# Will this change to a Trainium2 kernel pass its check?

The kernel runs 3 model parts in a row (pe, gru, lumina) on the 8 cores of one Trainium2 chip. It is written with Tile and Bass and kept as a source tree under src/, which a build step joins into one file. The check builds it, runs it in the instruction-level simulator with the race detector on, and compares the outputs with a reference. The source before the change passes.

## The change

~~~diff
--- a/src/lumina/attention.py
+++ b/src/lumina/attention.py
@@ -6,7 +6,6 @@
     nc, sb = k.nc, k.sb
     maxima, rows, probs, done = {}, {}, {}, {}
     turns[2].hold(k.pe)
-    k.pe.after(k.act, v)
     for h in range(HEADS):
         ps = sb.bank(BANKS_MAX[h])
         for t in range(TILES):
@@ -24,6 +23,7 @@
             inst = nc.tensor.matmul(ps[:, t * TOKENS : (t + 1) * TOKENS], lhsT=sb.l_ka[:, h, t * P : (t + 1) * P], rhs=sb.l_qa[:, h], start=True, stop=True)
         k.act.after(k.pe, k.pe.mark(inst))
         probs[h] = k.act.mark(nc.scalar.activation(out=sb.l_PT[:, h].rearrange("p t n -> p (t n)"), in_=ps, func=ACT.Exp, scale=SCALE))
+    k.pe.after(k.act, v)
     row(0)
     row(1)
     score(0)
--- a/src/lumina/enter.py
+++ b/src/lumina/enter.py
@@ -43,7 +43,7 @@
     return angles.spread(k, [(sb.l_angn[:, i], out[:, :].rearrange("p (c s b) -> p s c b", s=2, b=16)) for i, out in enumerate((sb.l_cosT, sb.l_sinT))])
 def blank_rows(k):
     k.pool.after(k.pool, k.pool.n)
-    k.pool.mark(k.nc.gpsimd.memset(k.sb.l_mix[64:128, 1], 0.0))
+    return k.pool.mark(k.nc.gpsimd.memset(k.sb.l_mix[64:128, 1], 0.0))
 def blank(k):
     nc, sb = k.nc, k.sb
     k.pool.after(k.pe, k.down_done)
--- a/src/lumina/plan.py
+++ b/src/lumina/plan.py
@@ -67,12 +67,4 @@
     ("l_y", V0 + 29696, (P, 12, 32), BF, "l_down", "end"),
     ("l_yn", V0 + 30464, (32, 1536), BF, "l_down", "end"),
 )
-AFTER_TRUNK = ("l_recv", "l_h2all", "l_rsall", "l_u", "l_bgu", "l_PT", "l_lnr", "l_rl", "l_m2", "l_send", "l_x2", "l_x2b", "l_c", "l_sq2", "l_rstd", "l_h2", "l_hid", "l_sg", "l_y", "l_yn", "g_yT")
-def trunk_use(rows):
-    return [row[0] for row in rows if row[0] not in AFTER_TRUNK]
-HEADS_USE = ("k_mats", "k_minus", "v_cols", "pe_x2", "pe_y0", "g_hT", "g_w_o", "g_b_o", "g_yT", "l_qa", "l_ka", "l_va", "l_m2", "l_PT", "l_lnr", "l_rl", "l_mix", "l_w_o", "l_send", "l_recv")
-END_USE = (
-    "k_mats", "k_eps", "v_cols", "w_dn_last", "pe_hid", "pe_x2", "pe_y0", "pe_y0n", "g_yT", "g_y1", "l_mod", "l_g2", "l_recv", "l_x2", "l_xT", "l_x2b", "l_c",
-    "l_sq2", "l_rstd", "l_h2", "l_h2all", "l_rsall", "l_w_gate", "l_w_up", "l_w_down", "l_sh2", "l_bgu", "l_u", "l_sg", "l_hid", "l_send", "l_y", "l_yn",
-)
 
--- a/src/schedule.py
+++ b/src/schedule.py
@@ -5,7 +5,7 @@
 from src.common.warm import warm
 from src.gru import layer as gru
 from src.gru.output import rows as rows_of
-from src.lumina import enter, fold, plan, project
+from src.lumina import enter, fold, project
 from src.lumina import layer as lumina
 from src.lumina import mlp as mlp_of_lumina
 from src.pe import layer as pe
@@ -17,7 +17,7 @@
     sb = k.sb
     y0, y0_last, y1 = Rows(k, "y0", 10, 768), Rows(k, "y0_last", 10, 256), Rows(k, "y1", 6, 768)
     y2 = [Rows(k, "y2a", 2, 768), Rows(k, "y2b", 2, 768)]
-    with passage(k, "trunk", plan.trunk_use(sb.rows), (), (y0, y1)):
+    with passage(k, "all", [row[0] for row in sb.rows], (y0, y1), (y0_last, *y2)):
         y, entry, angles = pe.run(k)
         angles.spread(k)
         ones, folded, y0_rows = enter.blank(k), fold.Fold(k), mlp.RowsOf(k, y, banks.of("rows0"))
@@ -37,29 +37,25 @@
         seventh.some(20)
         k.pe.after(k.act, narrow)
         project.seed(k, folded, (1,))
-        enter.blank_rows(k)
+        blanked = enter.blank_rows(k)
         k.x.arrived(k.pool, "nall")
         wide_rows, narrow_rows = (0, sb.pe_y0n[:, 0, 0:768], (k.act, wide)), (8, sb.pe_y0n[0:32, 1, 0:768], (k.act, narrow))
         k.x.to_first([y0.pieces(k, wide_rows, narrow_rows), y1.pieces(k, (4, sb.g_y1[0:32, 1], (k.act, last)))])
-        for out in (y0, y1):
-            out.sent(k)
         turns, v = project.run(k, folded, angles.mark, ones, seventh.some)
-    early = gru.Early(k, g)
-    with passage(k, "heads", plan.HEADS_USE):
+        early, shifted = gru.Early(k, g), []
+        k.pe.after(k.pool, blanked)
         lumina.weigh_heads(k, turns, v, early, lambda: mlp.output_chunk(k, y, 7, seventh.ps, seventh.mark))
-    shifted = []
-    sixth = mlp.LateChunk(k, 6, banks.of("down_late"), [(k.dve, k.dve.n)])
-    def send_early():
-        free = (k.act, k.act.n), (k.dve, k.dve.n)
-        mark = early.rows()
-        shifted.append(mlp_of_lumina.shift_columns(k, free))
-        sixth.some(16)
-        k.x.arrived(k.pool, "att1")
-        k.x.to_first([y1.pieces(k, (0, sb.g_y1[0:64, 0], mark))])
-    def send_rows(part, rows, *ready):
-        k.x.to_first([y2[part].pieces(k, (0, rows, *ready))])
-        y2[part].sent(k)
-    with passage(k, "end", plan.END_USE, (y0, y1), (y0_last, *y2)):
+        sixth = mlp.LateChunk(k, 6, banks.of("down_late"), [(k.dve, k.dve.n)])
+        def send_early():
+            free = (k.act, k.act.n), (k.dve, k.dve.n)
+            mark = early.rows()
+            shifted.append(mlp_of_lumina.shift_columns(k, free))
+            sixth.some(16)
+            k.x.arrived(k.pool, "att1")
+            k.x.to_first([y1.pieces(k, (0, sb.g_y1[0:64, 0], mark))])
+        def send_rows(part, rows, *ready):
+            k.x.to_first([y2[part].pieces(k, (0, rows, *ready))])
+            y2[part].sent(k)
         x2 = lumina.middle(k, x, send_early, sixth.some)
         mlp.output_chunk(k, y, 6, sixth.ps, sixth.mark)
         wide, narrow = mlp.late_rows(k, y, banks.of("rows0_late"))
~~~

## Review

The diff merges the passages "trunk", "heads" and "end" of src/schedule.py into one passage "all", removes out.sent for y0 and y1, and adds a wait on blanked. This look starts from the hunk in src/schedule.py: which calls run in which order around the merged passage, and where does the name passage come from?

~~~text
$ cat -n src/schedule.py | sed -n '1,80p'
1	from concourse import mybir
2	from src.common import banks, tables
3	from src.common.results import Rows
4	from src.common.sections import passage
5	from src.common.warm import warm
6	from src.gru import layer as gru
7	from src.gru.output import rows as rows_of
8	from src.lumina import enter, fold, plan, project
9	from src.lumina import layer as lumina
10	from src.lumina import mlp as mlp_of_lumina
11	from src.pe import layer as pe
12	from src.pe import mlp
13	def run(k):
14	    with k.tc.manual_schedule(engines={mybir.EngineType.SP}):
15	        stages(k)
16	def stages(k):
17	    sb = k.sb
18	    y0, y0_last, y1 = Rows(k, "y0", 10, 768), Rows(k, "y0_last", 10, 256), Rows(k, "y1", 6, 768)
19	    y2 = [Rows(k, "y2a", 2, 768), Rows(k, "y2b", 2, 768)]
20	    with passage(k, "trunk", plan.trunk_use(sb.rows), (), (y0, y1)):
21	        y, entry, angles = pe.run(k)
22	        angles.spread(k)
23	        ones, folded, y0_rows = enter.blank(k), fold.Fold(k), mlp.RowsOf(k, y, banks.of("rows0"))
24	        weights = lumina.Late(k)
25	        g, late = gru.run(k, entry, weights.beside, folded, angles.make)
26	        x, free = enter.norm_and_send(k, g, late, lambda: y0_rows.turn(range(3)))
27	        weights.behind()
28	        folded.scale()
29	        folded.weights()
30	        last = rows_of(k, sb.l_xT[:, 0:6], (k.dve, x), banks.of("rows1_late"), sb.g_y1[:, 1], k.act)
31	        y0_rows.turn(range(3, 6))
32	        wide, narrow = y0_rows.copy(slice(0, 768))
33	        for line, mark in free:
34	            k.pe.after(line, mark)
35	        project.seed(k, folded, (0,))
36	        seventh = mlp.LateChunk(k, 7, banks.of("down_last"), [(k.act, last)])
37	        seventh.some(20)
38	        k.pe.after(k.act, narrow)
39	        project.seed(k, folded, (1,))
40	        enter.blank_rows(k)
41	        k.x.arrived(k.pool, "nall")
42	        wide_rows, narrow_rows = (0, sb.pe_y0n[:, 0, 0:768], (k.act, wide)), (8, sb.pe_y0n[0:32, 1, 0:768], (k.act, narrow))
43	        k.x.to_first([y0.pieces(k, wide_rows, narrow_rows), y1.pieces(k, (4, sb.g_y1[0:32, 1], (k.act, last)))])
44	        for out in (y0, y1):
45	            out.sent(k)
46	        turns, v = project.run(k, folded, angles.mark, ones, seventh.some)
47	    early = gru.Early(k, g)
48	    with passage(k, "heads", plan.HEADS_USE):
49	        lumina.weigh_heads(k, turns, v, early, lambda: mlp.output_chunk(k, y, 7, seventh.ps, seventh.mark))
50	    shifted = []
51	    sixth = mlp.LateChunk(k, 6, banks.of("down_late"), [(k.dve, k.dve.n)])
52	    def send_early():
53	        free = (k.act, k.act.n), (k.dve, k.dve.n)
54	        mark = early.rows()
55	        shifted.append(mlp_of_lumina.shift_columns(k, free))
56	        sixth.some(16)
57	        k.x.arrived(k.pool, "att1")
58	        k.x.to_first([y1.pieces(k, (0, sb.g_y1[0:64, 0], mark))])
59	    def send_rows(part, rows, *ready):
60	        k.x.to_first([y2[part].pieces(k, (0, rows, *ready))])
61	        y2[part].sent(k)
62	    with passage(k, "end", plan.END_USE, (y0, y1), (y0_last, *y2)):
63	        x2 = lumina.middle(k, x, send_early, sixth.some)
64	        mlp.output_chunk(k, y, 6, sixth.ps, sixth.mark)
65	        wide, narrow = mlp.late_rows(k, y, banks.of("rows0_late"))
66	        warm(k, banks.of("warm_wo2"), 5)
67	        tables.use(k, tables.SILU)
68	        k.x.arrived(k.pool, "h2b")
69	        y0_last.spread(k, (0, sb.pe_y0n[:, 0, 768:1024], (k.act, wide)), (8, sb.pe_y0n[0:32, 1, 768:1024], (k.act, narrow)))
70	        for out in (y0, y1):
71	            out.arrived(k, k.sp)
72	        k.x.arrived(k.sp, "h2b")
73	        mlp_of_lumina.run(k, x2, shifted[0], (k.act, narrow), send_rows)
74	        y0_last.off(k, k.pool)
75	        k.x.departed(k.pool, k.x.so_far())
76	    y0.store(k, k.outs[0], slice(0, 768), (k.nc.sync,) * 2)
77	    y1.store(k, k.outs[1])
78	    with passage(k, "wide", (), (y0_last,)):
79	        y0_last.arrived(k, k.sp)
80	    y0_last.store(k, k.outs[0], slice(768, 1024))
~~~

The schedule shows that lines 44-45 call out.sent for y0 and y1 before project.run, that lines 70-71 wait for the same rows on k.sp, and that the second position of passage's row lists moves. Which code stands behind passage, Rows and their methods sent, arrived, pieces, spread and off, and who calls passage and sent in src?

~~~text
$ grep -rnE 'def passage|class Rows|def (sent|arrived|pieces|spread|off|store|to_first|departed|so_far|after|mark|hold)\b|passage\(|\.sent\(|\.hold\(' src
src/pe/first.py:50:    def spread(self, i, *parts):
src/pe/mlp.py:91:class RowsOf:
src/pe/project.py:78:        before.hold(k.pe)
src/pe/attention.py:61:def hold(k, s, job):
src/pe/attention.py:108:        p.turns[0, which].hold(k.pe)
src/pe/attention.py:114:        p.turns[i, 1].hold(k.pe)
src/schedule.py:20:    with passage(k, "trunk", plan.trunk_use(sb.rows), (), (y0, y1)):
src/schedule.py:45:            out.sent(k)
src/schedule.py:48:    with passage(k, "heads", plan.HEADS_USE):
src/schedule.py:61:        y2[part].sent(k)
src/schedule.py:62:    with passage(k, "end", plan.END_USE, (y0, y1), (y0_last, *y2)):
src/schedule.py:78:    with passage(k, "wide", (), (y0_last,)):
src/schedule.py:81:    with passage(k, "first", (), y2[:1]):
src/schedule.py:84:    with passage(k, "last", (), y2[1:]):
src/common/sections.py:3:def passage(k, name, uses, rows=(), sends=()):
src/common/lines.py:7:    def mark(self, inst):
src/common/lines.py:15:    def after(self, line, value):
src/common/stream.py:17:    def pieces(self, key, parts, free=(), most=LANES):
src/common/stream.py:29:    def arrived(self, line, i):
src/common/results.py:3:class Rows:
src/common/results.py:8:    def pieces(self, k, *pieces):
src/common/results.py:17:    def sent(self, k):
src/common/results.py:19:    def spread(self, k, *pieces):
src/common/results.py:27:        self.sent(k)
src/common/results.py:28:    def off(self, k, line):
src/common/results.py:31:    def arrived(self, k, line):
src/common/results.py:36:    def store(self, k, out, cols=slice(None), queues=()):
src/common/rope.py:5:    def spread(self, k, jobs, parts=range(4)):
src/common/rope.py:32:    def hold(self, line):
src/common/exchange.py:25:    def to_first(self, sends):
src/common/exchange.py:39:    def arrived(self, line, key):
src/common/exchange.py:44:    def off(self, line, key):
src/common/exchange.py:49:    def so_far(self):
src/common/exchange.py:51:    def departed(self, line, counts):
src/lumina/reduce.py:6:def spread(k, m, ps, mark):
src/lumina/layer.py:18:    def spread(self, k):
src/lumina/attention.py:8:    turns[2].hold(k.pe)
~~~

The import at src/schedule.py line 4 names src.common.sections as the source of passage. This look asks what passage does with its name, its list of tiles and its two lists of rows on entry and on exit.

~~~text
$ cat -n src/common/sections.py | sed -n '1,60p'
1	from contextlib import contextmanager
2	@contextmanager
3	def passage(k, name, uses, rows=(), sends=()):
4	    lines = (k.pe, k.act, k.dve, k.pool) if uses else ()
5	    done = {(r.got, 1): [r.buf[:, :, :]] for r in rows}
6	    if uses:
7	        fin = k.tc.alloc_semaphore(f"fin_{name}")
8	        done[fin, len(lines)] = k.sb.whole(uses)
9	        done |= {(r.out, 1): [r.buf[:, :, :]] for r in sends}
10	    with k.tc.tile_critical(name=name, done=done):
11	        yield
12	        for line in lines:
13	            line.after(line, line.n)
14	            line.e.nop().then_inc(fin, 1)
~~~

The import at src/schedule.py line 3 names src.common.results as the source of Rows. This look asks what sent, arrived and pieces do, and which semaphore and which tile the rows y0 and y1 depend on.

~~~text
$ cat -n src/common/results.py | sed -n '1,80p'
1	from src.common.names import BF, CORES
2	SLOTS = 16
3	class Rows:
4	    def __init__(self, k, name, blocks, width):
5	        self.name, self.keys, self.by_owner = name, [], False
6	        self.buf = k.nc.dram_tensor(f"rows_{name}", [blocks, CORES, SLOTS, width], BF)
7	        self.got, self.out = (k.tc.alloc_semaphore(f"{word}_{name}") for word in ("got", "out"))
8	    def pieces(self, k, *pieces):
9	        key, parts = f"{self.name}_{len(self.keys)}", []
10	        for at, src, *marks in pieces:
11	            for pair in marks:
12	                k.pool.after(*pair)
13	            blocks = self.buf[at : at + src.shape[0] // SLOTS]
14	            parts.append(([blocks[:, rank] for rank in range(CORES)], src))
15	        self.keys.append(key)
16	        return key, parts
17	    def sent(self, k):
18	        k.nc.gpsimd.nop().then_inc(self.out, 1)
19	    def spread(self, k, *pieces):
20	        for i, (at, src, (line, mark)) in enumerate(pieces):
21	            key, n = f"{self.name}_{i}", src.shape[0]
22	            k.pool.after(line, mark)
23	            dst = self.buf[:, :, :, :].rearrange("i c b d -> (i c b) d").rearrange("(c r) d -> c r d", c=CORES)
24	            k.x.send(key, dst[:, at * SLOTS : at * SLOTS + n], src, apart=True, repeat="R p f -> S R p f")
25	            self.keys.append(key)
26	        self.by_owner = True
27	        self.sent(k)
28	    def off(self, k, line):
29	        for key in self.keys:
30	            k.x.off(line, key)
31	    def arrived(self, k, line):
32	        for key in self.keys:
33	            k.x.arrived(line, key)
34	        line.e.clobber_nop([line.e.lower_ap(self.buf[:, :, :, :])])
35	        line.e.nop().then_inc(self.got, 1)
36	    def store(self, k, out, cols=slice(None), queues=()):
37	        rows, queues = self.buf[:, :, :, :].rearrange("i c b d -> (i c b) d"), queues or (k.nc.sync,)
38	        if self.by_owner:
39	            dst, src = out[:, cols].rearrange("(i c b) d -> c b i d", c=CORES, b=SLOTS), rows.rearrange("(c i b) d -> c b i d", c=CORES, b=SLOTS)
40	            parts = [(dst[c], src[c]) for c in range(CORES)]
41	        else:
42	            dst, src = (ap.rearrange("(r b) d -> b r d", b=SLOTS) for ap in (out[:, cols], rows))
43	            each = src.shape[1] // len(queues)
44	            parts = [(dst[:, at : at + each], src[:, at : at + each]) for at in range(0, src.shape[1], each)]
45	        for i, (out_part, part) in enumerate(parts):
46	            queues[i % len(queues)].dma_start(out=out_part, in_=part, cond=k.pid < 1)
~~~

passage puts a wait of every line on itself and a fin count of 4 at its end, so the merge removes the two inner fins; done of "all" no longer lists the out semaphores of y0 and y1. Rows.store is called outside. The hunk in src/lumina/attention.py moves the wait on v: which banks and tiles does PE touch before it now?

~~~text
$ cat -n src/lumina/attention.py | sed -n '1,80p'
1	from src.common import banks, softmax
2	from src.common.names import ACT, AXIS, P
3	from src.lumina.config import HEADS, SCALE, TILES, TOKENS
4	BANKS_MAX, BANKS_ROW, BANKS_SCORE, BANKS_OUT = (banks.of(n) for n in ("l_max", "l_row", "l_score", "l_out"))
5	def run(k, turns, v, beside, idle, spare):
6	    nc, sb = k.nc, k.sb
7	    maxima, rows, probs, done = {}, {}, {}, {}
8	    turns[2].hold(k.pe)
9	    k.pe.after(k.act, v)
10	    for h in range(HEADS):
11	        ps = sb.bank(BANKS_MAX[h])
12	        for t in range(TILES):
13	            inst = nc.tensor.matmul(ps[:, t * TOKENS : (t + 1) * TOKENS], lhsT=sb.l_qa[:, h, t * P : (t + 1) * P], rhs=sb.l_ka[:, h], start=True, stop=True)
14	        k.dve.after(k.pe, k.pe.mark(inst))
15	        maxima[h] = k.dve.mark(nc.vector.reduce_max(out=sb.l_m2[:, 2 * h : 2 * h + 2], in_=ps.rearrange("p (t n) -> p t n", t=TILES), axis=AXIS.X))
16	    ring = softmax.Pass(BANKS_ROW)
17	    def row(h):
18	        copier = (k.act, k.act, k.dve)[h]
19	        rows[h] = copier, softmax.max_rows(k, sb.l_m2[:, 2 * h : 2 * h + 2], maxima[h], TILES, ring, sb.l_qa[64:65, h], copier)
20	    def score(h):
21	        ps = sb.bank(BANKS_SCORE[h])
22	        k.pe.after(*rows[h])
23	        for t in range(TILES):
24	            inst = nc.tensor.matmul(ps[:, t * TOKENS : (t + 1) * TOKENS], lhsT=sb.l_ka[:, h, t * P : (t + 1) * P], rhs=sb.l_qa[:, h], start=True, stop=True)
25	        k.act.after(k.pe, k.pe.mark(inst))
26	        probs[h] = k.act.mark(nc.scalar.activation(out=sb.l_PT[:, h].rearrange("p t n -> p (t n)"), in_=ps, func=ACT.Exp, scale=SCALE))
27	    row(0)
28	    row(1)
29	    score(0)
30	    row(2)
31	    spare()
32	    spared = k.dve.n
33	    score(1)
34	    score(2)
35	    for h in range(HEADS):
36	        k.pe.after(k.dve, spared if h == HEADS - 1 else maxima[h])
37	        beside(h)
38	        for t in range(TILES):
39	            done[h] = softmax.value_unit(k, sb.bank(BANKS_OUT[h])[:, 0:TOKENS], sb.l_va[:, t, h], sb.l_PT[:, h, t], probs[h], t == 0, t == TILES - 1)
40	    idle()
41	    mixed = {}
42	    for group in ((0, 1), (2,)):
43	        slot = group[0] // 2
44	        for h in group:
45	            mine, sums = softmax.halves(h == 1)
46	            k.act.after(k.pe, done[h])
47	            inst = softmax.log(k, sb.l_lnr[mine, slot], sb.bank(BANKS_OUT[h])[sums, 0:TOKENS])
48	        k.act.chain(inst)
49	        rows = slice(0, 64 * len(group))
50	        k.dve.after(k.act, k.act.mark(softmax.inverse(k, sb.l_rl[rows, slot], sb.l_lnr[rows, slot])))
51	        for h in group:
52	            mine = softmax.halves(h == 1)[0]
53	            k.dve.after(k.pe, done[h])
54	            mixed[h] = k.dve.mark(nc.vector.tensor_mul(sb.l_mix[mine, h // 2], sb.bank(BANKS_OUT[h])[mine, 0:TOKENS], sb.l_rl[mine, slot]))
55	    return mixed
~~~

The hunk in src/lumina/attention.py takes its banks from BANKS_MAX, and src/schedule.py names further bank lists through banks.of. Open question: which stages use these lists?

~~~text
$ grep -rnE 'BANKS_|banks\.of|^ +"?[a-z0-9_]+"?: .*[0-9]|sb\.bank\(' src
src/pe/first.py:29:        norm.turn(self.k, self.n, t, banks.of("tile"), project.BANK_SPARE, IDLE.get(t, 0))
src/pe/output.py:5:BANKS_OWN = banks.of("own")
src/pe/output.py:15:        ps = sb.bank_bf(BANKS_OWN[half])[:, 0 : 4 * OWN].rearrange("p (k t) -> p k t", k=4)
src/pe/output.py:29:        self.bank = sb.bank(banks.of(f"wo{j}"))[:, 0 : KC * n].rearrange("p (m t) -> p m t", t=n)
src/pe/output.py:36:        self.norm = norm.Stepwise(k, line, self.x, self.xb, self.c, sq, rs, WIDTH, consts.eps(k, EPS), banks.of(f"norm{j}"))
src/pe/mlp.py:6:BANKS, BANKS_FIRST, BANKS_DOWN = banks.of("up"), banks.of("up0"), banks.of("down")
src/pe/mlp.py:16:    ps, each = k.sb.bank(BANKS_FIRST[part]), HC // 4
src/pe/mlp.py:36:        ps = sb.bank(BANKS[j % 4])[:, 0 : OWN - FIRST]
src/pe/mlp.py:63:        ps = sb.bank(BANKS_DOWN[m % 4])[:, 0:OWN]
src/pe/mlp.py:79:        self.ps, self.cols = k.sb.bank(bank)[:, 0:OWN], slice((m - NOW) * P, (m - NOW + 1) * P)
src/pe/project.py:4:BANK_Q, BANK_K, BANKS_TURN, BANK_V, BANK_SPARE = (banks.of(n) for n in ("q", "k", "pair", "v", "spare"))
src/pe/project.py:10:    ps = sb.bank(BANKS_TURN[0])
src/pe/project.py:18:    pv = sb.bank(BANKS_TURN[1])[:, 0:P]
src/pe/project.py:26:    f.cqk = k.dve.mark(k.nc.vector.tensor_copy(k.sb.v_cqk[:, :], k.sb.bank(BANKS_TURN[0])[:, 0:2]))
src/pe/project.py:46:    ps = sb.bank((BANK_Q, BANK_K)[which])[:, 0:n]
src/pe/project.py:57:    ps = sb.bank(BANK_V)[:, 0:n]
src/pe/project.py:80:    bank = BANKS_TURN[which] if bank is None else bank
src/pe/project.py:86:    ps = sb.bank(BANK_V)[:, 0:n].rearrange("p (t h f) -> p t h f", h=2, f=64)
src/pe/attention.py:6:BANKS_NARROW, BANKS_WIDE, BANKS_FIRST = banks.of("max")[:1], banks.of("max")[1:2], banks.of("max_first")[::2]
src/pe/attention.py:7:BANKS_SCORE, BANKS_OUT, BANKS_EARLY = banks.of("score"), banks.of("out"), banks.of("tile")
src/pe/attention.py:16:        self.narrow, self.wide, self.wide_first = (softmax.Pass(slots) for slots in (BANKS_NARROW, BANKS_WIDE, BANKS_FIRST))
src/pe/attention.py:17:        self.score_ring, self.early_ring = softmax.Pass(BANKS_SCORE), softmax.Pass(BANKS_EARLY)
src/pe/attention.py:60:    return k.sb.bank(BANKS_OUT[job[1]])[:, 0 : tiles * EACH].rearrange("p (t e) -> p t e", e=EACH)
src/pe/attention.py:92:    bank, at = (BANKS_OUT[1 - t], 0) if j == LAST else (BANKS_OUT[1], t)
src/pe/attention.py:100:        src = k.sb.bank_bf(BANKS_OUT[1 - t])[:, 0 : tiles * P].rearrange("p (c w) -> p c w", w=each)
src/pe/attention.py:134:                ahead(JOBS.index(job), BANKS_OUT[job[1]])
src/pe/attention.py:150:                    later[i + DIVIDE].append(lambda job=job: behind(JOBS.index(job), BANKS_OUT[job[1]], s.weighed[*job, TILES - 1]))
src/gru/output.py:7:        self.banks = [k.sb.bank(bank)[:, 0 : self.each * self.n].rearrange("p (m t) -> p m t", t=self.n) for bank in banks]
src/gru/layer.py:25:    g, late = entry.g, output.Output(k, 2, 1, banks.of("late"))
src/gru/layer.py:28:        warm(k, banks.of("warm_gru"), 2)
src/gru/layer.py:38:        self.k, self.g, self.part = k, g, output.Output(k, 0, 2, (banks.of("early"),))
src/gru/layer.py:49:        return k.act, output.rows(k, k.sb.g_yT[:, :, :], (k.act, self.kept), banks.of("rows1_early"), k.sb.g_y1[:, 0], k.act)
src/gru/state.py:4:BANK_A, BANK_B = banks.of("state")
src/gru/state.py:11:    a, b = (k.sb.bank(bank)[:, 0 : GROUPS * SEQ] for bank in (BANK_A, BANK_B))
src/gru/state.py:18:    a, b = (sb.bank(bank)[:, 0 : GROUPS * SEQ].rearrange("p (j b) -> p j b", b=SEQ) for bank in (BANK_A, BANK_B))
src/gru/steps.py:5:BANKS_RX, BANKS_Z, BANK_H = banks.of("gate_rx"), banks.of("gate_z"), banks.of("gate_h")
src/gru/steps.py:24:    rx, z = input_pieces(k, pair, "r n", k.sb.bank(BANKS_RX[pair % 2])), input_pieces(k, pair, "z", k.sb.bank(BANKS_Z[pair % 2]))
src/gru/steps.py:33:    rx, z, h = sb.bank(BANKS_RX[pair % 2]), sb.bank(BANKS_Z[pair % 2]), sb.bank(BANK_H)
src/gru/steps.py:45:    rx, z, h = sb.bank(BANKS_RX[s // 2 % 2]), sb.bank(BANKS_Z[s // 2 % 2]), sb.bank(BANK_H)
src/schedule.py:23:        ones, folded, y0_rows = enter.blank(k), fold.Fold(k), mlp.RowsOf(k, y, banks.of("rows0"))
(95 lines in all)
~~~

src/schedule.py imports src.common.banks at line 2 and calls banks.of for rows and chunks around the joined passages. This look asks which PSUM banks each of these names stands for and which of them are shared.

~~~text
$ cat -n src/common/banks.py | sed -n '1,80p'
1	from src.common.stages import STAGES
2	ROWS = (
3	    ("tile", (0, 1), "start", "qkv", ()),
4	    ("q", (2,), "start", "qkv", ()),
5	    ("k", (3,), "start", "qkv", ()),
6	    ("pair", (4, 5), "start", "qkv", ()),
7	    ("v", (6,), "start", "qkv", ()),
8	    ("spare", (7,), "start", "qkv", ()),
9	    ("max", (0, 1, 2), "att", "att", ()),
10	    ("max_first", (1, 2, 3, 4), "att", "att", ("max",)),
11	    ("score", (3, 4, 5), "att", "att", ("max_first",)),
12	    ("out", (6, 7), "att", "att", ()),
13	    ("own", (1, 2), "att", "att", ("max", "max_first")),
14	    ("wo0", (0,), "att", "att", ("max",)),
15	    ("norm0", (1, 2), "att", "att", ("max", "max_first", "own")),
16	    ("wo1", (0,), "wo", "wo", ()),
17	    ("norm1", (1, 2), "wo", "wo", ()),
18	    ("up0", (3, 4, 0, 1), "wo", "up", ("wo1", "norm1")),
19	    ("wo2", (5,), "wo", "wo", ()),
20	    ("norm2", (6, 7), "wo", "wo", ()),
21	    ("up", (2, 5, 6, 7), "up", "up", ()),
22	    ("down", (0, 1, 2, 3), "down", "down", ()),
23	    ("rows0", (4, 7), "gru_out", "gru_out", ()),
24	    ("gate_rx", (0, 1), "gru", "gru", ()),
25	    ("gate_z", (2, 3), "gru", "gru", ()),
26	    ("gate_h", (4,), "gru", "gru", ()),
27	    ("state", (5, 6), "down", "gru", ()),
28	    ("warm_gru", (7,), "gru", "gru", ()),
29	    ("shift", (7, 3), "gru", "gru", ("gate_z", "warm_gru")),
30	    ("angles", (1,), "gru", "gru", ("gate_rx",)),
31	    ("late", (1, 3), "gru", "gru_out", ("gate_rx", "gate_z", "shift", "angles")),
32	    ("norm_x", (0, 2), "gru_out", "l_in", ()),
33	    ("rows1_late", (5,), "gru_out", "l_in", ()),
34	    ("down_last", (5,), "l_in", "l_qkv", ("rows1_late",)),
35	    ("warm_in", (3,), "l_in", "l_in", ()),
36	    ("pack", (0, 1, 2), "l_qkv", "l_qkv", ()),
37	    ("mean", (3, 4), "l_qkv", "l_qkv", ()),
38	    ("l_v", (6, 7), "l_qkv", "l_qkv", ()),
39	    ("l_score", (0, 1, 2), "l_att", "l_att", ()),
40	    ("l_max", (3, 4, 6), "l_att", "l_att", ()),
41	    ("l_out", (3, 4, 5), "l_att", "l_att", ("l_max",)),
42	    ("l_row", (7, 2), "l_att", "l_att", ("l_score",)),
43	    ("warm_att", (7,), "l_att", "l_att", ("l_row",)),
44	    ("early", (7,), "l_att", "l_att", ("l_row", "warm_att")),
45	    ("part", (0, 1, 2, 6), "l_wo", "l_wo", ()),
46	    ("sum", (7, 0), "l_wo", "l_wo", ("part",)),
47	    ("rows1_early", (2,), "l_wo", "l_wo", ("part",)),
48	    ("l_norm", (3, 4), "l_wo", "l_wo", ()),
49	    ("down_late", (5,), "l_wo", "l_wo", ()),
50	    ("shift2", (6,), "l_wo", "l_wo", ("part",)),
51	    ("warm_wo2", (6,), "l_wo", "l_wo", ("part", "shift2")),
52	    ("rows0_late", (7,), "l_wo", "l_wo", ("sum",)),
53	    ("gate", (0, 2, 3, 5), "l_ff", "l_ff", ()),
54	    ("gated", (1, 6, 4, 7), "l_ff", "l_ff", ()),
55	    ("part2", (0, 1, 2, 6), "l_down", "l_down", ()),
56	    ("sum2", (3, 4), "l_down", "l_down", ()),
57	    ("rows2", (5, 7, 0, 1), "l_down", "l_down", ("part2",)),
58	)
59	def checked(rows):
60	    stage, table = STAGES.index, {}
61	    for i, (name, banks, first, last, _) in enumerate(rows):
62	        for other, others, a, b, _ in rows[:i]:
63	            meet = stage(first) <= stage(b) and stage(a) <= stage(last) and set(banks) & set(others)
64	            assert not meet or other in rows[i][4], (other, name)
65	        table[name] = banks
66	    return table
67	TABLE = checked(ROWS)
68	def of(name):
69	    banks = TABLE[name]
70	    return banks[0] if len(banks) == 1 else banks
~~~

src/schedule.py line 46 takes turns and v from project.run in src/lumina/project.py. This look asks which engine writes and reads which bank up to the mark v, and what orders PE against those reads.

~~~text
$ cat -n src/lumina/project.py | sed -n '1,80p'
1	from src.common import banks, consts, norm, rope, vectors
2	from src.common.names import ACT, ALU, P
3	from src.lumina.config import EPS, TOKENS, XC
4	BANKS, BANKS_MEAN, BANKS_V = banks.of("pack"), banks.of("mean"), banks.of("l_v")
5	def packs(k):
6	    sb, low, high = k.sb, slice(0, 64), slice(64, 128)
7	    return (
8	        ("lumina_gq", [(low, sb.l_qa[0:64, 0], k.act), (high, sb.l_qa[0:64, 1], k.act)]),
9	        ("lumina_gqk", [(low, sb.l_qa[0:64, 2], k.act), (high, sb.l_ka[0:64, 0], k.act)]),
10	        ("lumina_gk", [(low, sb.l_ka[0:64, 1], k.act), (high, sb.l_ka[0:64, 2], k.dve)]),
11	    )
12	def seed(k, fold, tiles):
13	    for i in range(3) if 0 in tiles else ():
14	        fold.seed(k.sb.bank(BANKS[i])[:, 0:TOKENS], i * P, P, True)
15	    for t in tiles:
16	        fold.seed(k.sb.bank(BANKS_V[t])[:, 0:192], 384, 192, False)
17	def product(k, i, fold):
18	    nc, sb = k.nc, k.sb
19	    ps = sb.bank(BANKS[i])[:, 0:TOKENS]
20	    for c in range(XC):
21	        k.pe.after(k.dve, fold.folded[0, c])
22	        inst = nc.tensor.matmul(ps, lhsT=sb.l_w_qkv[:, c, i * P : (i + 1) * P], rhs=sb.l_nall[:, :, c], start=False, stop=(c == XC - 1), skip_group_check=True)
23	    raw = k.pe.mark(inst)
24	    k.act.after(k.pe, raw)
25	    return raw, k.act.mark(nc.scalar.activation(out=sb.l_sq[:, i], in_=ps, func=ACT.Square))
26	def head_norm(k, i, raw, square, gain):
27	    nc, sb = k.nc, k.sb
28	    ms = sb.bank(BANKS_MEAN[i % 2])[:, 0:TOKENS]
29	    k.pe.after(k.act, square)
30	    mean = k.pe.mark(nc.tensor.matmul(ms, lhsT=sb.k_head[:, :], rhs=sb.l_sq[:, i], start=True, stop=True))
31	    m = norm.root(k, BANKS_MEAN[i % 2], TOKENS, mean, 1, consts.eps(k, EPS), sb.l_ln[:, i], sb.l_rs[:, i])
32	    k.dve.after(k.pe, raw)
33	    k.dve.after(k.act, m)
34	    return k.dve.mark(nc.vector.scalar_tensor_tensor(out=sb.l_qg[:, i], in0=sb.bank(BANKS[i])[:, 0:TOKENS], scalar=vectors.col(k, gain), in1=sb.l_rs[:, i], op0=ALU.mult, op1=ALU.mult))
35	def values(k, fold, t):
36	    nc, sb = k.nc, k.sb
37	    ps = sb.bank(BANKS_V[t])[:, 0:192]
38	    for c in range(XC):
39	        k.pe.after(k.dve, fold.folded[1, c])
40	        for i in range(4):
41	            rows = ps[32 * i : 32 * i + 32]
42	            inst = nc.tensor.matmul(rows, lhsT=sb.l_nall[:, 4 * t + i, c], rhs=sb.l_w_qkv[:, c, 384:576], start=False, stop=(c == XC - 1), skip_group_check=True)
43	    return k.pe.mark(inst)
44	def keep_values(k, t, mark):
45	    nc, sb = k.nc, k.sb
46	    ps = sb.bank(BANKS_V[t])[:, 0:192]
47	    k.act.after(k.pe, mark)
48	    for head in range(3):
49	        at = 64 * (head % 2)
50	        inst = nc.scalar.copy(sb.l_va[:, t, head, at : at + 64], ps[:, 64 * head : 64 * head + 64])
51	    return k.act.mark(inst)
52	def turn(k, i, mark):
53	    return rope.add(k, mark, BANKS[i], TOKENS, k.sb.l_t1[:, i], k.sb.l_t2[:, i], packs(k)[i][1])
54	def angled(k, i, normed):
55	    sb = k.sb
56	    return rope.products(k, sb.l_qg[:, i], (k.dve, normed), sb.l_cosT[:, :], sb.l_sinT[:, :], sb.l_t1[:, i], sb.l_t2[:, i], None)
57	def run(k, fold, tables, ones, fill):
58	    gains = [gain for gain, _ in packs(k)]
59	    k.dve.after(k.act, tables)
60	    k.act.after(k.pool, ones)
61	    k.x.arrived(k.pe, "nall")
62	    raws, squares, marks, turns = {}, {}, {}, {}
63	    for i in range(2):
64	        raws[i], squares[i] = product(k, i, fold)
65	    marks[0] = angled(k, 0, head_norm(k, 0, raws[0], squares[0], gains[0]))
66	    raws[2], squares[2] = product(k, 2, fold)
67	    marks[1] = angled(k, 1, head_norm(k, 1, raws[1], squares[1], gains[1]))
68	    v0 = values(k, fold, 0)
69	    marks[2] = angled(k, 2, head_norm(k, 2, raws[2], squares[2], gains[2]))
70	    v1 = values(k, fold, 1)
71	    turns[0] = turn(k, 0, marks[0])
72	    turns[1] = turn(k, 1, marks[1])
73	    keep_values(k, 0, v0)
74	    fill(6)
75	    turns[2] = turn(k, 2, marks[2])
76	    fill(6)
77	    return turns, keep_values(k, 1, v1)
~~~

The bank lists show l_max bank 6 equal to l_v bank 6, which ACT reads at src/lumina/project.py lines 44-51, while l_row bank 7 is behind the moved wait; turns[2] follows keep_values(0) at lines 73-75. Which SBUF bytes do l_PT, l_m2, l_lnr, l_rl, l_mix, l_send and l_recv share, and with what?

~~~text
$ cat -n src/lumina/plan.py | sed -n '1,80p'
1	from src.common.names import BF, F32, P
2	from src.pe.plan import A0, W_DN
3	W0 = 68608
4	V0 = 4096
5	L0, L1 = A0, A0 + 29184 + 18048
6	ROWS = (
7	    ("l_w_qkv", W0, (P, 12, 576), BF, "down", "l_qkv"),
8	    ("l_w_o", W0 + 13824, (P, 2, 1536), BF, "down", "l_wo"),
9	    ("l_w_mod", W_DN, (P, 12, 1152), BF, "start", "qkv"),
10	    ("l_w_gate", W0 + 47616, (P, 12, 512), BF, "gru", "l_ff"),
11	    ("l_w_up", W0 + 59904, (P, 12, 512), BF, "gru", "l_ff"),
12	    ("l_w_down", W0 + 72192, (P, 4, 1536), BF, "gru", "l_down"),
13	    ("l_silu", 3264, (P, 12), BF, "start", "wo"),
14	    ("l_modown", 3296, (P, 9), F32, "start", "gru"),
15	    ("l_mod", 3360, (P, 8, 9), F32, "start", "end"),
16	    ("l_g1", 3648, (P, 12), F32, "start", "end"),
17	    ("l_g2", 3712, (P, 12), F32, "start", "end"),
18	    ("l_th", 3776, (P, 12), F32, "start", "gru"),
19	    ("l_c0", 3872, (P, 12), F32, "start", "gru"),
20	    ("l_nT", L0 + 25856, (P, 6, 32), BF, "l_in", "l_in"),
21	    ("l_cx", L0 + 26240, (P, 6, 32), F32, "l_in", "l_in"),
22	    ("l_sqx", L0 + 27008, (P, 6, 32), BF, "l_in", "l_in"),
23	    ("l_rx", L0 + 27392, (P, 2, 32), F32, "l_in", "l_in"),
24	    ("l_nall", L0 + 7680, (P, 8, 6, 32), BF, "up", "l_qkv"),
25	    ("l_sh", 3936, (P, 12), BF, "start", "end"),
26	    ("l_brow", W0 + 22272, (P, 576), BF, "gru", "l_qkv"),
27	    ("l_f0", L0 + 5120, (P, 576), F32, "gru", "l_in"),
28	    ("l_f1", L0 + 10752, (P, 576), F32, "gru", "l_in"),
29	    ("l_f2", L0 + 13056, (P, 576), F32, "gru", "l_in"),
30	    ("l_f3", L0 + 15360, (P, 576), F32, "gru", "l_in"),
31	    ("l_f4", L0 + 52480, (P, 576), F32, "gru", "l_in"),
32	    ("l_f5", W0 + 19968, (P, 576), F32, "gru", "l_in"),
33	    ("l_xT", L1, (P, 12, 32), BF, "l_in", "l_wo"),
34	    ("l_angx", W0 + 84480, (P, 8, 2, 32, 2), BF, "gru", "l_in"),
35	    ("l_angn", L0 + 7424, (P, 2, 2, 32), BF, "up", "l_in"),
36	    ("l_cosT", W0 + 86784, (P, 256), BF, "gru", "l_qkv"),
37	    ("l_sinT", W0 + 87296, (P, 256), BF, "gru", "l_qkv"),
38	    ("l_recv", V0, (P, 8, 384), BF, "l_in", "l_down"),
39	    ("l_h2all", V0 + 6144, (P, 8, 12, 32), BF, "l_in", "l_ff"),
40	    ("l_sq", V0 + 18432, (P, 3, 256), BF, "l_qkv", "l_qkv"),
41	    ("l_rs", V0 + 19968, (P, 3, 256), F32, "l_qkv", "l_qkv"),
42	    ("l_ln", V0 + 23040, (P, 3, 256), F32, "l_qkv", "l_qkv"),
43	    ("l_qg", V0 + 26112, (P, 3, 256), BF, "l_qkv", "l_qkv"),
44	    ("l_t1", V0 + 27648, (P, 3, 256), BF, "l_qkv", "l_qkv"),
45	    ("l_t2", V0 + 29184, (P, 3, 256), BF, "l_qkv", "l_qkv"),
46	    ("l_qa", W_DN + 19456, (P, 3, 256), BF, "gru", "l_att"),
47	    ("l_ka", W_DN + 20992, (P, 3, 256), BF, "gru", "l_att"),
48	    ("l_va", W_DN + 22528, (P, 2, 3, 128), BF, "gru", "l_att"),
49	    ("l_PT", V0 + 35328, (P, 3, 2, 256), BF, "l_att", "l_att"),
50	    ("l_lnr", V0 + 38400, (P, 2, 256), F32, "l_att", "l_att"),
51	    ("l_rl", V0 + 40448, (P, 2, 256), F32, "l_att", "l_att"),
52	    ("l_m2", V0 + 42496, (P, 6), BF, "l_att", "l_att"),
53	    ("l_mix", V0 + 42528, (P, 2, 256), BF, "l_in", "l_wo"),
54	    ("l_send", V0 + 43552, (P, 8, 12, 32), BF, "l_wo", "l_down"),
55	    ("l_x2", V0 + 18432, (P, 12, 32), F32, "l_wo", "l_down"),
56	    ("l_x2b", V0 + 19968, (P, 12, 32), BF, "l_wo", "l_wo"),
57	    ("l_c", V0 + 20736, (P, 12, 32), F32, "l_wo", "l_wo"),
58	    ("l_sq2", V0 + 22272, (P, 12, 32), BF, "l_wo", "l_wo"),
59	    ("l_rstd", V0 + 23040, (P, 2, 32), F32, "l_wo", "l_wo"),
60	    ("l_rsall", V0 + 33536, (P, 8, 32), F32, "l_in", "l_ff"),
61	    ("l_u", V0 + 19968, (P, 2, 256), F32, "l_ff", "l_ff"),
62	    ("l_sh2", 1312, (P, 12), BF, "start", "end"),
63	    ("l_bgu", 1280, (P, 8), F32, "start", "end"),
64	    ("l_h2", V0 + 23296, (P, 12, 32), BF, "l_wo", "l_wo"),
65	    ("l_hid", V0 + 24064, (P, 4, 256), BF, "l_ff", "l_down"),
66	    ("l_sg", V0 + 26112, (P, 2, 256), F32, "l_ff", "l_ff"),
67	    ("l_y", V0 + 29696, (P, 12, 32), BF, "l_down", "end"),
68	    ("l_yn", V0 + 30464, (32, 1536), BF, "l_down", "end"),
69	)
70	AFTER_TRUNK = ("l_recv", "l_h2all", "l_rsall", "l_u", "l_bgu", "l_PT", "l_lnr", "l_rl", "l_m2", "l_send", "l_x2", "l_x2b", "l_c", "l_sq2", "l_rstd", "l_h2", "l_hid", "l_sg", "l_y", "l_yn", "g_yT")
71	def trunk_use(rows):
72	    return [row[0] for row in rows if row[0] not in AFTER_TRUNK]
73	HEADS_USE = ("k_mats", "k_minus", "v_cols", "pe_x2", "pe_y0", "g_hT", "g_w_o", "g_b_o", "g_yT", "l_qa", "l_ka", "l_va", "l_m2", "l_PT", "l_lnr", "l_rl", "l_mix", "l_w_o", "l_send", "l_recv")
74	END_USE = (
75	    "k_mats", "k_eps", "v_cols", "w_dn_last", "pe_hid", "pe_x2", "pe_y0", "pe_y0n", "g_yT", "g_y1", "l_mod", "l_g2", "l_recv", "l_x2", "l_xT", "l_x2b", "l_c",
76	    "l_sq2", "l_rstd", "l_h2", "l_h2all", "l_rsall", "l_w_gate", "l_w_up", "l_w_down", "l_sh2", "l_bgu", "l_u", "l_sg", "l_hid", "l_send", "l_y", "l_yn",
77	)
~~~

The plan puts l_PT, l_lnr, l_rl, l_m2, l_mix and l_send at V0 + 35328 to V0 + 49696, each in its own range among the rows printed; foreign tiles there stay unseen. HEADS_USE holds l_w_o, l_send and l_recv; the lost fin stood before rows1_early on bank 2, shared with part. Who in src/lumina uses part, sum, early, beside and l_mix?

~~~text
$ grep -rnE 'banks\.of\("(part|sum|shift2|l_norm|early|warm_att)|for n in \("(part|sum)|l_mix|beside|send_early|early\b|output\.[a-z]+\(|reduce\.[a-z]+\(|attention\.run|l_send|middle' src/lumina
src/lumina/reduce.py:7:    dst, src = k.sb.l_send[:, :, m], ps.rearrange("p (s t) -> p s t", t=OWN)
src/lumina/reduce.py:18:            k.x.scatter(f"{key}{i}", dst, k.sb.l_send[:, :, chunks].rearrange("p s m t -> p s (m t)"), (k.pool, behind))
src/lumina/output.py:6:BANKS, BANKS_SUM, BANKS_NORM, BANK_SPARE = (banks.of(n) for n in ("part", "sum", "l_norm", "warm_wo2"))
src/lumina/output.py:18:        return nc.tensor.matmul(banks_of(m), lhsT=w, rhs=sb.l_mix[:, chunk], start=chunk == 0, stop=chunk == 1)
src/lumina/output.py:25:        spreads.append(reduce.spread(k, m, banks_of(m), mark))
src/lumina/output.py:26:        reduce.send(k, "att", spreads, "nall")
src/lumina/output.py:34:        reduce.gated(k, "att", part, BANKS_SUM[part], GATE_A, x2)
src/lumina/layer.py:2:def prefetch_early(k):
src/lumina/layer.py:8:    def beside(self):
src/lumina/layer.py:22:def weigh_heads(k, turns, v, early, spare):
src/lumina/layer.py:23:    mixed = attention.run(k, turns, v, early.seed, early.make, spare)
src/lumina/layer.py:24:    early.keep()
src/lumina/layer.py:25:    output.partials(k, mixed)
src/lumina/layer.py:26:def middle(k, x, idle, fill):
src/lumina/layer.py:27:    return output.finish(k, x, idle, fill)
src/lumina/mlp.py:70:        spreads.append(reduce.spread(k, m, ps, k.pe.mark(inst)))
src/lumina/mlp.py:71:        reduce.send(k, "ff", spreads, "h2b")
src/lumina/mlp.py:79:    sums, mark = reduce.total(k, "ff", half, BANKS_SUM[half])
src/lumina/mlp.py:81:    each = reduce.count(half) // 2
src/lumina/plan.py:53:    ("l_mix", V0 + 42528, (P, 2, 256), BF, "l_in", "l_wo"),
src/lumina/plan.py:54:    ("l_send", V0 + 43552, (P, 8, 12, 32), BF, "l_wo", "l_down"),
src/lumina/plan.py:70:AFTER_TRUNK = ("l_recv", "l_h2all", "l_rsall", "l_u", "l_bgu", "l_PT", "l_lnr", "l_rl", "l_m2", "l_send", "l_x2", "l_x2b", "l_c", "l_sq2", "l_rstd", "l_h2", "l_hid", "l_sg", "l_y", "l_yn", "g_yT")
src/lumina/plan.py:73:HEADS_USE = ("k_mats", "k_minus", "v_cols", "pe_x2", "pe_y0", "g_hT", "g_w_o", "g_b_o", "g_yT", "l_qa", "l_ka", "l_va", "l_m2", "l_PT", "l_lnr", "l_rl", "l_mix", "l_w_o", "l_send", "l_recv")
src/lumina/plan.py:76:    "l_sq2", "l_rstd", "l_h2", "l_h2all", "l_rsall", "l_w_gate", "l_w_up", "l_w_down", "l_sh2", "l_bgu", "l_u", "l_sg", "l_hid", "l_send", "l_y", "l_yn",
src/lumina/enter.py:46:    k.pool.mark(k.nc.gpsimd.memset(k.sb.l_mix[64:128, 1], 0.0))
src/lumina/attention.py:5:def run(k, turns, v, beside, idle, spare):
src/lumina/attention.py:37:        beside(h)
src/lumina/attention.py:54:            mixed[h] = k.dve.mark(nc.vector.tensor_mul(sb.l_mix[mine, h // 2], sb.bank(BANKS_OUT[h])[mine, 0:TOKENS], sb.l_rl[mine, slot]))
~~~

src/lumina/layer.py lines 24-27 run early.keep and output.partials in the heads and output.finish as the middle, so the lost fin lay between partials and finish; src/lumina/output.py line 6 holds their banks. Does PE wait for all reads of each part bank before finish calls the early rows?

~~~text
$ cat -n src/lumina/output.py | sed -n '1,55p'
1	from src.common import banks, consts, norm
2	from src.common.names import P
3	from src.common.warm import warm
4	from src.lumina import mod, reduce
5	from src.lumina.config import EPS, GATE_A, KC, OWN, PARTS, TOKENS, WIDTH
6	BANKS, BANKS_SUM, BANKS_NORM, BANK_SPARE = (banks.of(n) for n in ("part", "sum", "l_norm", "warm_wo2"))
7	def partials(k, mixed):
8	    nc, sb = k.nc, k.sb
9	    spreads, banks_of = [], lambda m: sb.bank(BANKS[m % 4])[:, 0:TOKENS]
10	    for i in range(2):
11	        k.stream.wait(k.pe, f"l_w_o{i}")
12	    def product(m, chunk):
13	        if m >= 4 and chunk == 0:
14	            k.pe.after(*spreads[m - 4])
15	        for h in ((0, 1), (2,))[chunk]:
16	            k.pe.after(k.dve, mixed[h])
17	        w = sb.l_w_o[:, chunk, m * P : (m + 1) * P]
18	        return nc.tensor.matmul(banks_of(m), lhsT=w, rhs=sb.l_mix[:, chunk], start=chunk == 0, stop=chunk == 1)
19	    for m in range(4):
20	        product(m, 0)
21	    for m in range(KC):
22	        if m >= 4:
23	            product(m, 0)
24	        mark = k.pe.mark(product(m, 1))
25	        spreads.append(reduce.spread(k, m, banks_of(m), mark))
26	        reduce.send(k, "att", spreads, "nall")
27	def finish(k, x_mark, idle, fill):
28	    nc, sb = k.nc, k.sb
29	    idle()
30	    parts = []
31	    k.dve.after(k.dve, x_mark)
32	    for part, chunks in enumerate(PARTS):
33	        x2 = sb.l_x2[:, chunks]
34	        reduce.gated(k, "att", part, BANKS_SUM[part], GATE_A, x2)
35	        rounded = k.dve.mark(nc.vector.tensor_add(sb.l_x2b[:, chunks], x2, sb.l_xT[:, chunks]))
36	        x2_mark = k.dve.mark(nc.vector.tensor_add(x2, x2, sb.l_xT[:, chunks]))
37	        parts += [(sb.l_x2b[:, m], k.dve, rounded) for m in range(chunks.start, chunks.stop)]
38	    total = norm.sums(k, parts, BANKS_NORM[0], OWN)
39	    def gather(part, mark):
40	        chunks = PARTS[part]
41	        k.pool.after(k.dve, mark)
42	        k.x.gather(f"h2{'ab'[part]}", sb.l_h2all[:, :, chunks].rearrange("p r c t -> p r (c t)"), sb.l_h2[:, chunks].rearrange("p c t -> p (c t)"), (k.pool, "att1"))
43	    steps = norm.split_norm(
44	        k, x2_mark, sb.l_x2[:, :, :], total, sb.l_c[:, :, :], sb.l_sq2[:, :, :], sb.l_rstd[:, 1], sb.l_rstd[:, 0], KC, OWN, WIDTH,
45	        consts.eps(k, EPS), BANKS_NORM, sb.l_h2[:, :, :], sb.l_g2[:, :], PARTS, gather,
46	    )
47	    next(steps)
48	    warm(k, BANK_SPARE, 3)
49	    k.pool.after(k.act, norm.finish(steps))
50	    k.x.gather("root", sb.l_rsall[:, :, :], sb.l_rstd[:, 0])
51	    fill()
52	    return x2_mark
~~~

Lines 9-25 of src/lumina/output.py make PE wait for spreads m - 4 from m = 4 on, so these lines do not order PE after the spread of m = 10, whose bank is BANKS[10 % 4] = bank 2, the bank of rows1_early. early.rows passes only kept at src/gru/layer.py line 49. Which waits does rows put before its first write to that bank?

~~~text
$ cat -n src/gru/output.py | sed -n '1,60p'
1	from src.common.names import P
2	from src.gru.config import FIRST_BLOCK, KC, SEQ
3	PAIR = 2 * SEQ
4	class Output:
5	    def __init__(self, k, first, pairs, banks):
6	        self.k, self.first, self.pairs, self.n, self.each = k, first, pairs, PAIR * pairs, KC // len(banks)
7	        self.banks = [k.sb.bank(bank)[:, 0 : self.each * self.n].rearrange("p (m t) -> p m t", t=self.n) for bank in banks]
8	    def seed(self, parts=(0, 1)):
9	        k, sb, x0 = self.k, self.k.sb, SEQ * FIRST_BLOCK + PAIR * self.first
10	        chunk = [self.banks[m // self.each][:, m % self.each] for m in range(KC)]
11	        for m in range(KC) if 0 in parts else ():
12	            rhs = sb.pe_y0[:, m, x0 : x0 + self.n]
13	            k.nc.tensor.matmul(chunk[m], lhsT=sb.k_ident[:, :], rhs=rhs, start=m % self.each == 0, stop=False, skip_group_check=True)
14	        for m in range(KC) if 1 in parts else ():
15	            lhs = sb.g_b_o[:, m * P : (m + 1) * P]
16	            k.nc.tensor.matmul(chunk[m], lhsT=lhs, rhs=sb.k_ones[0:1, 0 : self.n], start=False, stop=False, skip_group_check=True)
17	        for i in range(8):
18	            k.stream.wait(k.pe, f"g_w_o{i}")
19	    def add(self, g, i):
20	        k, sb = self.k, self.k.sb
21	        last = 2 * (self.first + self.pairs)
22	        for chunks, line, marks in ((range(4), k.act, g.heads), (range(4, KC), k.dve, g.tails)):
23	            k.pe.after(line, marks[last])
24	            for m in range(self.each):
25	                at = (self.each * i + m) * P
26	                for c in chunks:
27	                    lhs = sb.g_w_o[:, c, at : at + P]
28	                    inst = self.product(i, m, lhs, c)
29	        return k.pe.mark(inst)
30	    def product(self, i, m, lhs, c):
31	        at = 64 * self.first + 48
32	        rhs = self.k.sb.g_hT[:, c].rearrange("p s b -> p (s b)")[:, at : at + 64 * self.pairs - 32]
33	        if self.pairs == 2:
34	            rhs = self.k.sb.g_hT[:, c, 1:5].rearrange("p (i s) b -> p i (s b)", i=2)[:, :, 16:48]
35	        return self.k.nc.tensor.matmul(self.banks[i][:, m], lhsT=lhs, rhs=rhs, start=False, stop=c == KC - 1, skip_group_check=True)
36	def rows(k, x, mark, bank, out, line):
37	    n = x.shape[2]
38	    ps = k.sb.bank_bf(bank)[0:n, 0 : KC * P]
39	    k.pe.after(*mark)
40	    for m in range(KC):
41	        inst = k.nc.tensor.transpose(ps[:, m * P : (m + 1) * P], x[:, m], k.sb.k_ident[:, :])
42	    line.after(k.pe, k.pe.mark(inst))
43	    return line.mark((k.nc.scalar.copy if line is k.act else k.nc.vector.tensor_copy)(out[0:n], ps))
~~~

rows shows one wait before its transposes, line 39, on the mark that the caller passes, and src/gru/layer.py line 49 passes kept of ACT. early.keep runs before output.partials, so kept does not cover the later spread of m = 10. Still unread are the engine in reduce.spread and the waits of mlp.LateChunk. Does the check report a race on bank 2?

## Verdict

1. The change joins three passages and drops two inner barriers (src/common/sections.py lines 12-14), moves PE's wait on v, and lets PE wait for blanked.
2. Bank 6 is l_v and l_max. PE now writes it before the wait on v, but keep_values(0) stands before turns[2] in src/lumina/project.py lines 73-75, and PE holds turns[2]. rope.hold was not read; likely safe. Bank 7 (l_row) is written after the moved wait.
3. l_mix: the memset precedes PE's new wait on blanked. Likely safe.
4. The row of l_PT, l_lnr, l_rl, l_m2 and l_send meets no other row of src/lumina/plan.py; tiles of other plans were not read, so this stays open. The sent calls of y0 and y1 leave together with their entries in done; likely harmless.
5. Weightiest: src/common/banks.py lines 45 and 47 give bank 2 to part and rows1_early. In partials, m = 10 uses BANKS[2] = bank 2. PE waits for spreads[m - 4], at most spreads[7], so the read by the spread of m = 10 is not awaited. Before, the end of "heads" awaited it.
6. Now finish calls idle, send_early and early.rows. rows asks for kept alone (src/gru/output.py line 39), a mark older than partials, then transposes into bank 2. That overwrite is unordered with the spread's read. Open: a wait in LateChunk on k.dve.n, and the spread's engine, could cover it; neither was read. It likely fires as a data race.

Forecast: data race.

## The check

~~~text
tile_stack_pe_gru_lumina.py: 47 modules, 2420 lines
E   concourse.bass_interp.WorkerRaceCondition: Worker process crashed during simulation: 1 (exit code 1), 2 (exit code 1), 3 (exit code 1), 4 (exit code 1), 5 (exit code 1), 6 (exit code 1), 7 (exit code 1), 8 (exit code 1)
E   Worker 1 raised bass_rust.PsumBankConflict: PSUM bank conflict (core 0): Activation READ(psum_banks) and the earlier PE WRITE(psum_banks) both use PSUM bank 2, partitions 0-31, and nothing orders them: the earlier instruction is PE instruction #2648 and engine Activation is only synchronized with PE instructions through #2645. Two engines may not access one 2048-byte PSUM bank within the same 32-partition quadrant at the same time, reads included and whether or not their bytes overlap (here partitions 0-63 on PE and 0-127 on Activation): the bank is one single-ported RAM per partition and the hardware does not arbitrate. On trn2 the NEFF runs to completion and NRT reports TRAINIUM_NC_ERROR_TYPE_PSUM_COLLISION (NRT_EXEC_COMPLETED_WITH_ERR, code 1004), a colliding read can return corrupted data and a colliding Activation or DVE write is mostly dropped; measured for every pairing of a PE write, an Activation read or write and a DVE read or write in one block, clean across quadrants and across banks. Order the two with a semaphore wait, or put them on different banks. (neuron-cc's sc
E   Prior Instruction I-5312 :  PE Matmult out=[dt.bfloat16@psum_banks_set+2048:[[8192, 64], [1, 128]]] in=[dt.bfloat16@timed_kernel/k_mats_94_set:[[512, 128], [1, 128]], dt.bfloat16@timed_kernel/g_yT_174_set:[[384, 128], [1, 64]]] start_tensor_calc=True stop_tensor_calc=True is_transpose=True tile_size=(128, 64) tile_position=(0, 0)  layer=timed_kernel
E   Current Instruction I-5303 : ACT TensorCopy wait:S[line_pe]>=330 out=[dt.bfloat16@timed_kernel/l_send_222_set+320:[[3072, 128], [384, 8], [1, 32]]] in=[dt.float32@psum_banks_set+1024:[[4096, 128], [1, 256]]]  update:S[line_act]++1 layer=timed_kernel
E   Prior WRITE AP: PhysicalAccessPattern(ap=[[8192, 64], [1, 128]], offset=2048, dtype=dt.bfloat16, dynamic_ap_info=None, memref='psum_banks', memsetref='psum_banks_set', shape_register=None, bass_ap=None)
E   Current READ AP: PhysicalAccessPattern(ap=[[4096, 128], [1, 256]], offset=1024, dtype=dt.float32, dynamic_ap_info=None, memref='psum_banks', memsetref='psum_banks_set', shape_register=None, bass_ap=None)
E   Prior Instruction Traceback:
E     File "test_sim_stack_pe_gru_lumina.py", line 1161, in test_tile_stack_pe_gru_lumina
E       _rtest()
E     File "test_sim_stack_pe_gru_lumina.py", line 867, in test_tile_stack_pe_gru_lumina
E       _ret = tile_stack_pe_gru_lumina_kernel(tc, ins, outs)
E     File "src/main.py:35, in tile_stack_pe_gru_lumina_kernel
E       schedule__run(k)
E     File "src/schedule.py:15, in schedule__run
E       schedule__stages(k)
E     File "src/schedule.py:59, in schedule__stages
E       x2 = lumina_layer__middle(k, x, send_early, sixth.some)
E     File "src/lumina/layer.py:27, in lumina_layer__middle
E       return lumina_output__finish(k, x, idle, fill)
E     File "src/lumina/output.py:29, in lumina_output__finish
E       idle()
E     File "src/schedule.py:51, in send_early
E       mark = early.rows()
E     File "src/gru/layer.py:49, in rows
E       return k.act, gru_output__rows(k, k.sb.g_yT[:, :, :], (k.act, self.kept), common_banks__of("rows1_early"), k.sb.g_y1[:, 0], k.act)
E     File "src/gru/output.py:41, in gru_output__rows
E       inst = k.nc.tensor.transpose(ps[:, m * common_names__P : (m + 1) * common_names__P], x[:, m], k.sb.k_ident[:, :])
E   Current Instruction Traceback:
E     File "test_sim_stack_pe_gru_lumina.py", line 1161, in test_tile_stack_pe_gru_lumina
E       _rtest()
E     File "test_sim_stack_pe_gru_lumina.py", line 867, in test_tile_stack_pe_gru_lumina
E       _ret = tile_stack_pe_gru_lumina_kernel(tc, ins, outs)
E     File "src/main.py:35, in tile_stack_pe_gru_lumina_kernel
E       schedule__run(k)
E     File "src/schedule.py:15, in schedule__run
E       schedule__stages(k)
E     File "src/schedule.py:47, in schedule__stages
E       lumina_layer__weigh_heads(k, turns, v, early, lambda: pe_mlp__output_chunk(k, y, 7, seventh.ps, seventh.mark))
E     File "src/lumina/layer.py:25, in lumina_layer__weigh_heads
E       lumina_output__partials(k, mixed)
...
E       spreads.append(lumina_reduce__spread(k, m, banks_of(m), mark))
E     File "src/lumina/reduce.py:11, in lumina_reduce__spread
E       return line, line.mark(copy(dst, src))
E   (The other workers' errors are in this exception's `raised`, and on stderr.)
1 failed
~~~

## Finding the cause

The race on bank 2 came out: ACT copies into l_send + 320, which is 10 * 32, while PE transposes for rows1_early. The traceback leads into spread of src/lumina/reduce.py. Which engine does spread choose for m = 10, and what do send and gated wait for?

~~~text
$ cat -n src/lumina/reduce.py | sed -n '1,60p'
1	from src.common.names import P
2	from src.lumina import mod
3	from src.lumina.config import OWN, PARTS
4	def count(part):
5	    return PARTS[part].stop - PARTS[part].start
6	def spread(k, m, ps, mark):
7	    dst, src = k.sb.l_send[:, :, m], ps.rearrange("p (s t) -> p s t", t=OWN)
8	    line, copy = ((k.act, k.nc.scalar.copy), (k.dve, k.nc.vector.tensor_copy))[m % 2]
9	    line.after(k.pe, mark)
10	    k.x.departed(line, k.send_free)
11	    return line, line.mark(copy(dst, src))
12	def send(k, key, spreads, behind):
13	    for i, chunks in enumerate(PARTS):
14	        if len(spreads) == chunks.stop:
15	            for line, mark in spreads[-2:]:
16	                k.pool.after(line, mark)
17	            dst = k.sb.l_recv[:, :, :].rearrange("p r (m t) -> p r m t", t=OWN)[:, :, chunks].rearrange("p r m t -> p r (m t)")
18	            k.x.scatter(f"{key}{i}", dst, k.sb.l_send[:, :, chunks].rearrange("p s m t -> p s (m t)"), (k.pool, behind))
19	def total(k, key, part, bank):
20	    cols, n = slice(PARTS[part].start * OWN, PARTS[part].stop * OWN), count(part) * OWN
21	    ps = k.sb.bank(bank)[:, 0:n]
22	    k.x.arrived(k.pe, f"{key}{part}")
23	    for r in range(8):
24	        inst = k.nc.tensor.matmul(ps, lhsT=k.sb.k_ident[:, :], rhs=k.sb.l_recv[:, r, cols], start=(r == 0), stop=(r == 7))
25	    return ps.rearrange("p (m t) -> p m t", t=OWN), k.pe.mark(inst)
26	def gated(k, key, part, bank, which, out):
27	    sums, mark = total(k, key, part, bank)
28	    gate = mod.vector(k, which, PARTS[part].start, count(part)).unsqueeze(2).broadcast_to([P, count(part), OWN])
29	    k.dve.after(k.pe, mark)
30	    return k.dve.chain(k.nc.vector.tensor_mul(out, sums, gate))
~~~

The same call chain runs through gru.Early, whose keep and rows use the mark kept. This look asks where kept is set relative to the partials, and what early uses of its banks.

~~~text
$ cat -n src/gru/layer.py | sed -n '34,52p'
34	    tables.use(k, tables.ATTENTION)
35	    return g, late
36	class Early:
37	    def __init__(self, k, g):
38	        self.k, self.g, self.part = k, g, output.Output(k, 0, 2, (banks.of("early"),))
39	    def seed(self, i):
40	        self.part.seed((i,))
41	    def make(self):
42	        self.made = self.part.add(self.g, 0)
43	    def keep(self):
44	        k = self.k
45	        k.act.after(k.pe, self.made)
46	        self.kept = k.act.mark(k.nc.scalar.copy(k.sb.g_yT[:, :, :], self.part.banks[0]))
47	    def rows(self):
48	        k = self.k
49	        return k.act, output.rows(k, k.sb.g_yT[:, :, :], (k.act, self.kept), banks.of("rows1_early"), k.sb.g_y1[:, 0], k.act)
~~~

The chunk sixth is created by mlp.LateChunk before early.rows runs, with a pair on k.dve. This look asks whether its constructor or some makes PE wait, and for which line.

~~~text
$ cat -n src/pe/mlp.py | sed -n '70,135p'
70	                    k.stream.wait(k.pe, f"w_dn{j // 4}")
71	            inst = nc.tensor.matmul(ps, lhsT=sb.w_dn[:, j, m * P : (m + 1) * P], rhs=sb.pe_hid[:, j], start=(j == 0), stop=(j == HC - 1))
72	        output_chunk(k, y, m, ps, k.pe.mark(inst))
73	        follow(m, y[m])
74	    k.down_done = k.pe.n
75	    return y
76	class LateChunk:
77	    def __init__(self, k, m, bank, free=()):
78	        self.k, self.free, self.next = k, free, 0
79	        self.ps, self.cols = k.sb.bank(bank)[:, 0:OWN], slice((m - NOW) * P, (m - NOW + 1) * P)
80	    def some(self, count=HC):
81	        k = self.k
82	        if not self.next:
83	            k.stream.wait(k.pe, "w_dn_last")
84	            for pair in self.free:
85	                k.pe.after(*pair)
86	        for j in range(self.next, min(self.next + count, HC)):
87	            inst = k.nc.tensor.matmul(self.ps, lhsT=k.sb.w_dn_last[:, j, self.cols], rhs=k.sb.pe_hid[:, j], start=(j == 0), stop=(j == HC - 1), skip_group_check=True)
88	        self.next += count
89	        if self.next >= HC:
90	            self.mark = k.pe.mark(inst)
91	class RowsOf:
92	    def __init__(self, k, y, banks):
93	        self.k, self.y = k, y
94	        self.a, self.b = k.sb.bank_bf(banks[0]), k.sb.bank_bf(banks[1])[0:32]
95	    def turn(self, chunks):
96	        k, sb = self.k, self.k.sb
97	        for m in chunks:
98	            k.pe.after(k.dve, self.y[m])
99	            k.nc.tensor.transpose(self.a[:, m * P : (m + 1) * P], sb.pe_y0[:, m, 0:P], sb.k_ident[:, :])
100	            inst = k.nc.tensor.transpose(self.b[:, m * P : (m + 1) * P], sb.pe_y0[:, m, P:OWN], sb.k_ident[:, :])
101	        self.turned = k.pe.mark(inst)
102	    def copy(self, cols):
103	        k, sb = self.k, self.k.sb
104	        k.act.after(k.pe, self.turned)
105	        wide = k.act.mark(k.nc.scalar.copy(sb.pe_y0n[:, 0, cols], self.a[:, cols]))
106	        return wide, k.act.mark(k.nc.scalar.copy(sb.pe_y0n[0:32, 1, cols], self.b[:, cols]))
107	def late_rows(k, y, bank):
108	    nc, sb, n = k.nc, k.sb, (KC - NOW) * P
109	    a, b, cols = sb.bank_bf(bank)[:, 0:n], sb.bank_bf(bank)[0:32, n : 2 * n], slice(NOW * P, KC * P)
110	    for m in range(NOW, KC):
111	        k.pe.after(k.dve, y[m])
112	        at = slice((m - NOW) * P, (m - NOW + 1) * P)
113	        nc.tensor.transpose(a[:, at], sb.pe_y0[:, m, 0:P], sb.k_ident[:, :])
114	        inst = nc.tensor.transpose(b[:, at], sb.pe_y0[:, m, P:OWN], sb.k_ident[:, :])
115	    k.act.after(k.pe, k.pe.mark(inst))
116	    wide = k.act.mark(nc.scalar.copy(sb.pe_y0n[:, 0, cols], a))
117	    return wide, k.act.mark(nc.scalar.copy(sb.pe_y0n[0:32, 1, cols], b))
~~~

A patch may add waits of PE through the lines' method after, which the grep found at src/common/lines.py line 15. This look asks how after and mark count and whether a wait on an already reached value is dropped.

~~~text
$ cat -n src/common/lines.py | sed -n '1,50p'
1	class Line:
2	    def __init__(self, tc, engine, name):
3	        self.e, self.name = engine, name
4	        self.sem = tc.alloc_semaphore(f"line_{name}")
5	        self.n = 0
6	        self.seen = {}
7	    def mark(self, inst):
8	        inst.then_inc(self.sem, 1)
9	        self.n += 1
10	        return self.n
11	    def chain(self, inst):
12	        value = self.mark(inst)
13	        self.after(self, value)
14	        return value
15	    def after(self, line, value):
16	        if value and self.seen.get(line.name, 0) < value:
17	            self.e.wait_ge(line.sem, value)
18	            self.seen[line.name] = value
19	class Batch:
20	    def __init__(self, tc, name):
21	        self.name, self.sem, self.n = name, tc.alloc_semaphore(f"batch_{name}"), 0
22	    def load(self, engine, out, in_):
23	        engine.dma_start(out=out, in_=in_).then_inc(self.sem, 16)
24	        self.n += 16
25	        return self
26	    def done(self, line):
27	        if line.seen.get(self.name, 0) < self.n:
28	            line.e.wait_ge(self.sem, self.n)
29	            line.seen[self.name] = self.n
~~~

send_early calls mlp_of_lumina.shift_columns with the pairs in free after early.rows. This look asks whether that function already makes PE wait for both pairs, so that an earlier wait would be the same wait moved up.

~~~text
$ cat -n src/lumina/mlp.py | sed -n '1,50p'
1	from src.common import banks
2	from src.common.names import ACT, ALU, P
3	from src.lumina import mod, reduce
4	from src.lumina.config import GATE_M, HC, KC, PARTS, TOKENS
5	BANKS_GATE, BANKS_UP, BANKS_DOWN, BANKS_SUM, BANKS_ROWS, BANK_SHIFT = (banks.of(n) for n in ("gate", "gated", "part2", "sum2", "rows2", "shift2"))
6	AHEAD = 3
7	def shift_columns(k, free):
8	    nc, sb, ps = k.nc, k.sb, k.sb.bank(BANK_SHIFT)[:, 0 : 2 * HC]
9	    for pair in (*free, (k.dve, k.gains)):
10	        k.pe.after(*pair)
11	    for i, (key, w) in enumerate((("l_gate", sb.l_w_gate), ("l_up", sb.l_w_up))):
12	        for i_half in range(2):
13	            k.stream.wait(k.pe, f"{key}{i_half}")
14	        for j in range(HC):
15	            for c in range(KC):
16	                out = ps[:, HC * i + j : HC * i + j + 1]
17	                inst = nc.tensor.matmul(out, lhsT=w[:, c, j * P : (j + 1) * P], rhs=sb.l_sh2[:, c : c + 1], start=(c == 0), stop=(c == KC - 1))
18	    k.dve.after(k.pe, k.pe.mark(inst))
19	    return k.dve.mark(nc.vector.tensor_copy(sb.l_bgu[:, :], ps))
20	def hidden(k, shifted, past):
21	    nc, sb = k.nc, k.sb
22	    hid, half = {}, PARTS[0].stop
23	    root = sb.l_rsall[:, :, :].rearrange("p r t -> p (r t)")
24	    k.act.after(k.dve, shifted)
25	    k.dve.after(k.dve, shifted)
26	    def products(w, ps, j, chunks):
27	        for c in chunks:
28	            inst = nc.tensor.matmul(ps, lhsT=w[:, c, j * P : (j + 1) * P], rhs=sb.l_h2all[:, :, c], start=(c == 0), stop=(c == KC - 1), skip_group_check=True)
29	        return inst
30	    pairs = [(j, *(sb.bank(banks_of[j])[:, 0:TOKENS] for banks_of in (BANKS_GATE, BANKS_UP))) for j in range(HC)]
31	    k.x.arrived(k.pe, "h2a")
32	    for j, gate, up in pairs:
33	        products(sb.l_w_gate, gate, j, range(half))
34	        if j == HC // 2:
35	            k.pe.after(*past)
36	        products(sb.l_w_up, up, j, range(half))
37	    k.x.arrived(k.pe, "h2b")
38	    k.x.arrived(k.dve, "root")
39	    for j, gate, up in pairs:
40	        sg, u = sb.l_sg[:, j % 2], sb.l_u[:, j % 2]
41	        k.dve.after(k.pe, k.pe.mark(products(sb.l_w_gate, gate, j, range(half, KC))))
42	        k.dve.after(k.dve, hid.get(j - 2))
43	        k.act.after(k.dve, k.dve.mark(nc.vector.tensor_mul(sg, gate, root)))
44	        silu = k.act.mark(nc.scalar.activation(out=sg, in_=sg, func=ACT.Silu, bias=sb.l_bgu[:, j : j + 1], scale=1.0))
45	        k.dve.after(k.pe, k.pe.mark(products(sb.l_w_up, up, j, range(half, KC))))
46	        k.dve.chain(nc.vector.tensor_mul(u, up, root))
47	        k.dve.after(k.act, silu)
48	        bias = sb.l_bgu[:, HC + j : HC + j + 1]
49	        hid[j] = k.dve.mark(nc.vector.scalar_tensor_tensor(out=sb.l_hid[:, j], in0=u, scalar=bias, in1=sg, op0=ALU.add, op1=ALU.mult))
50	    return hid
~~~

spread copies even m on ACT (src/lumina/reduce.py line 8), so m = 10 is an ACT read; keep marks kept before the partials; LateChunk waits inside some, after early.rows; shift_columns waits for both pairs of free, also after early.rows. Does one PE wait on the ACT pair of free, placed before early.rows, clear the conflict and leave nothing else?

The message names PSUM bank 2: PE's transpose at src/gru/output.py line 41 and ACT's copy at src/lumina/reduce.py line 11 into l_send + 320, so m = 10 (320 / 32). m = 10 uses BANKS[10 % 4] = bank 2, and rows1_early is bank 2 too. PE last waits in partials for spreads[7]. early.rows asks for kept, which ACT marks in early.keep before the partials; PE has by then waited for spreads[6], a later ACT mark, so after in src/common/lines.py adds no wait. So PE transposes while ACT may still read. The wait on ACT's last mark comes after early.rows, in shift_columns (src/lumina/mlp.py lines 9-10). The change set this off by joining "heads" and "end" in src/schedule.py: the fin of "heads", to which each of the four lines, ACT among them, adds after a wait on its own last mark, had stood between the two accesses.

~~~diff
--- a/src/schedule.py
+++ b/src/schedule.py
@@ -48,6 +48,7 @@
         sixth = mlp.LateChunk(k, 6, banks.of("down_late"), [(k.dve, k.dve.n)])
         def send_early():
             free = (k.act, k.act.n), (k.dve, k.dve.n)
+            k.pe.after(*free[0])
             mark = early.rows()
             shifted.append(mlp_of_lumina.shift_columns(k, free))
             sixth.some(16)
~~~

The check likely passes: PE then waits for ACT's mark of the m = 10 spread before it transposes into bank 2. The wait moves up one that shift_columns already made, and it depends on PE marks given earlier, so no new cycle is likely.

~~~text
tile_stack_pe_gru_lumina.py: 47 modules, 2421 lines
Relative error of output 0 in the simulator: 2.944e-03
Relative error of output 1 in the simulator: 4.072e-03
Relative error of output 2 in the simulator: 4.547e-03
1 passed
~~~

## Why

Joining "heads" and "end" in src/schedule.py removed the fin of "heads" between two uses of PSUM bank 2. In src/lumina/output.py, partials puts m = 10 there, and ACT copies it to l_send (src/lumina/reduce.py line 11). PE's latest wait on ACT was for the copy of m = 6; kept, which early.rows asks for, is older still and adds no wait. PE then transposed into rows1_early, also bank 2, and the first run stopped on PsumBankConflict. With only k.pe.after(*free[0]) added before early.rows, the check passed.

To carry away: bank 2 passed from ACT's copy of m = 10 to PE's transposes without conflict where a fin or PE's wait on the mark of that copy stood between them, and conflicted where PE had waited only for earlier ACT marks.

Read before the verdict: src/schedule.py:1-80, src/common/sections.py:1-60, src/common/results.py:1-80, src/lumina/attention.py:1-80, src/common/banks.py:1-80, src/lumina/project.py:1-80, src/lumina/plan.py:1-80, src/lumina/output.py:1-55, src/gru/output.py:1-60.
